# Will this change to a Trainium2 kernel pass its check?

The kernel runs 4 model parts in a row (deberta, vae, musicgen, opt350) on the 8 cores of one Trainium2 chip. It is written with Tile and Bass and kept as a source tree under src/, which a build step joins into one file. The check builds it, runs it in the instruction-level simulator with the race detector on, and compares the outputs with a reference. The source before the change passes.

## The change

~~~diff
--- a/src/common/norms.py
+++ b/src/common/norms.py
@@ -45,9 +45,10 @@
         self.env, self.x, self.tiles, self.n, self.eps, self.c, self.w = env, x, tiles, n, eps, c, w
     def _spread(self, v):
         return v.unsqueeze(1).to_broadcast([128, self.tiles, self.n])
+    def cast(self):
+        self.env.nc.scalar.copy(out=self.w[:], in_=self.x[:])
     def center(self):
         env, nc, n = self.env, self.env.nc, self.n
-        nc.scalar.copy(out=self.w[:], in_=self.x[:])
         ps = env.banks("a")[:, :n]
         for k in range(self.tiles):
             nc.tensor.matmul(ps, lhsT=env.consts.ones[:], rhs=self.w[:, k, :], start=k == 0, stop=k == self.tiles - 1)
@@ -55,19 +56,27 @@
         nc.vector.tensor_scalar_mul(mean[:], ps, 1.0 / (128 * self.tiles))
         nc.vector.tensor_tensor(out=self.c[:], in0=self.x[:], in1=self._spread(mean[:]), op=ALU.subtract)
         nc.vector.tensor_mul(out=self.w[:], in0=self.c[:], in1=self.c[:])
-    def scale(self, gain, bias, out):
+    def _each(self, v):
+        return v.unsqueeze(2).to_broadcast([128, self.tiles, self.n])
+    def root(self, gain):
         env, nc, n = self.env, self.env.nc, self.n
-        each = lambda v: v.unsqueeze(2).to_broadcast([128, self.tiles, n])
         ps = env.banks("a")[:n, 0:1]
         for k in range(self.tiles):
             nc.tensor.matmul(ps, lhsT=self.w[:, k, :], rhs=env.consts.ones[:, 0:1], start=k == 0, stop=k == self.tiles - 1)
-        v, diag = env.small((1,), F32, "cn_v")[:n], env.small((n,), F32, "cn_diag")[:n]
+        v, self.diag = env.small((1,), F32, "cn_v")[:n], env.small((n,), F32, "cn_diag")[:n]
         nc.vector.tensor_scalar(out=v, in0=ps, scalar1=1.0 / (128 * self.tiles), scalar2=self.eps, op0=ALU.mult, op1=ALU.add)
         rsqrt(env, v, 1)
-        nc.vector.tensor_mul(out=self.c[:], in0=self.c[:], in1=each(gain))
-        nc.vector.tensor_scalar_mul(diag, env.consts.identf[:n, :n], v)
+        nc.vector.tensor_mul(out=self.c[:], in0=self.c[:], in1=self._each(gain))
+        nc.vector.tensor_scalar_mul(self.diag, env.consts.identf[:n, :n], v)
+    def scale(self, bias, out):
+        env, nc, n = self.env, self.env.nc, self.n
         ps = env.banks("a")[:, :n]
-        nc.tensor.matmul(ps, lhsT=env.consts.onesf[:n, :], rhs=diag, start=True, stop=True)
+        nc.tensor.matmul(ps, lhsT=env.consts.onesf[:n, :], rhs=self.diag, start=True, stop=True)
         nc.vector.tensor_mul(out=self.c[:], in0=self.c[:], in1=self._spread(ps))
-        nc.vector.tensor_add(out=out, in0=self.c[:], in1=each(bias))
+        nc.vector.tensor_add(out=out, in0=self.c[:], in1=self._each(bias))
+    def run(self, gain, bias, out):
+        self.cast()
+        self.center()
+        self.root(gain)
+        self.scale(bias, out)
 
--- a/src/deberta/attention.py
+++ b/src/deberta/attention.py
@@ -102,9 +102,10 @@
             then()
         return store
     def store_b(ps):
-        src = forwards(ps[E:128, 0:512])
-        nc.vector.tensor_scalar_mul(send[E:128, 0:4, :], src, col(EVEN, E, 128))
-        nc.scalar.activation(out=send[E:128, 4:8, :], in_=src, func=ACT.Copy, scale=col(ODD, E, 128))
+        t = env.arena("d_qtmp")[:].rearrange("p (s t) -> p s t", s=4)[E:128]
+        nc.scalar.copy(out=t, in_=forwards(ps[E:128, 0:512]))
+        for half, mask in ((0, EVEN), (1, ODD)):
+            nc.gpsimd.tensor_scalar_mul(send[E:128, 4 * half : 4 * half + 4, :], t, col(mask, E, 128))
     def store_rest(ps):
         rows = lambda lo, hi, first, n: send_rest[lo:hi, first : first + n, :].rearrange("p s t -> p (s t)").rearrange("p (a b) -> p a b", b=128)
         nc.scalar.copy(out=rows(0, E, 0, 8), in_=forwards(ps[0:E, 0:256]))
--- a/src/deberta/mlp.py
+++ b/src/deberta/mlp.py
@@ -7,7 +7,7 @@
     def __init__(self, env, w, cols, vectors):
         self.env, self.w, self.cols, self.vectors = env, w, cols, vectors
         self.buf = lambda name: env.arena("dm_" + name)
-    def _product(self, terms, bias):
+    def _product(self, terms, bias, fill=lambda n: None):
         nc, one = self.env.nc, self.env.consts.row
         self.z, self.stats = [], RowStats(self.env, 128, 2)
         for h, at in enumerate(HALVES):
@@ -17,6 +17,8 @@
             for i, (lhs, rhs, col) in enumerate(mine):
                 out = ps[:, :384] if col is None else ps[:, col - at.start : col - at.start + 128]
                 nc.tensor.matmul(out, lhsT=lhs, rhs=rhs if col is not None else rhs[:, at], start=False, stop=i == len(mine) - 1)
+                if i % 6 == 5:
+                    fill(1)
             self.z.append(ps[:, :384])
             self.stats.add(h, ps[:, :384])
     def _normalize(self):
@@ -39,10 +41,10 @@
                     nc.tensor.matmul(ps[:, i * 128 : (i + 1) * 128], lhsT=self.w["up"][:, k, 128 * f : 128 * (f + 1)], rhs=self.x1t[:, k, :], start=k == 0, stop=k == KD - 1)
             for i, f in enumerate(range(f0, f0 + PER)):
                 nc.scalar.activation(out=self.hid[:, f, :], in_=ps[:, i * 128 : (i + 1) * 128], func=ACT.Gelu_apprx_tanh, bias=self.cols["b_up"][:, f : f + 1], scale=1.0)
-    def down(self):
+    def down(self, fill):
         terms = [(self.x1t[:, k, :], self.env.consts.ident[:], 128 * k) for k in range(KD)]
         terms += [(self.hid[:, k, :], self.w["down"][:, k, :], None) for k in range(KF)]
-        self._product(terms, 1)
+        self._product(terms, 1, fill)
         self._normalize()
     def result(self, out, ready):
         env, nc = self.env, self.env.nc
--- a/src/deberta/rest.py
+++ b/src/deberta/rest.py
@@ -13,9 +13,13 @@
         self.env.nc.vector.tensor_add(out=z[:], in0=ps[:, : KD * N].rearrange("p (k t) -> p k t", k=KD), in1=b)
     def _norm(self, z, which, out):
         norm = ColumnNorm(self.env, z, KD, N, EPS, self.buf("c"), self.buf("w"))
+        norm.cast()
+        yield ANY
         norm.center()
         yield ANY
-        norm.scale(self.cols[f"g_{which}"], self.cols[f"b_{which}"], out[:])
+        norm.root(self.cols[f"g_{which}"])
+        yield ANY
+        norm.scale(self.cols[f"b_{which}"], out[:])
     def _product(self, ps, j, terms):
         for i, (lhs, rhs) in enumerate(terms):
             self.env.nc.tensor.matmul(ps[:, N * j : N * (j + 1)], lhsT=lhs, rhs=rhs, start=i == 0, stop=i == len(terms) - 1)
--- a/src/opt350/layer.py
+++ b/src/opt350/layer.py
@@ -31,8 +31,7 @@
         nc.vector.tensor_add(out=z[:], in0=ps, in1=x[:])
         nc.vector.tensor_add(out=z[:], in0=z[:], in1=spread(self.v[bias], KD))
         n = ColumnNorm(self.env, z, KD, B, EPS, self.buf("c"), self.buf("w"))
-        n.center()
-        n.scale(self.v[f"g_{norm}"], self.v[f"b_{norm}"], out[:])
+        n.run(self.v[f"g_{norm}"], self.v[f"b_{norm}"], out[:])
     def attention(self, y2):
         env, nc = self.env, self.env.nc
         self.xt, got = self.buf("xT"), self.buf("all")
--- a/src/schedule.py
+++ b/src/schedule.py
@@ -57,8 +57,9 @@
     d.main.up()
     rest = Filler(env.tc)
     rest.add(d.rest.attention_output(d.mix_rest, d.own_rest))
+    d.main.down(rest.step)
     rest.drain()
-    d.main.down()
+    v.w.turn()
     v.share_first(d.main.t, d.cols["g_m"], d.cols["b_m"])
     rest.add(d.rest.mlp())
     d.main.result(v.xh[:, :, HALO : HALO + OWN], KC)
--- a/src/vae/layer.py
+++ b/src/vae/layer.py
@@ -15,7 +15,6 @@
     def prepare(self):
         env = self.env
         self.groups = Groups(env)
-        self.w.turn()
         self.edges, self.got = env.arena("v_edges"), env.arena("v_got1")
         env.nc.gpsimd.memset(self.edges[0:4, :], 0.0)
         self.x = Exchange(env, [self.got[:8], self.edges[0:4, :]], sems=2)
~~~

## Review

The diff moves d.main.down ahead of rest.drain, passes rest.step as fill, adds v.w.turn to the schedule and borrows the arena tile d_qtmp in store_b. Which lines of src/ set or use Filler, step, drain, turn and d_qtmp?

~~~text
$ grep -rnE 'class Filler|Filler\(|\.step\b|def step|drain\(|def turn|\.turn\(|d_qtmp|ANY\b|fill\(' src
src/opt350/layer.py:16:        self.v.turn()
src/deberta/layer.py:40:        self.heads.turn()
src/deberta/project.py:28:        self.a, self.b, self.t = env.arena("d_qa"), env.arena("d_qb"), env.arena("d_qtmp")
src/deberta/plan.py:13:    Buf("d_qtmp", (512,), F32, "d_in", "d_att"),
src/deberta/rest.py:3:from src.common.weave import ANY, PE
src/deberta/rest.py:17:        yield ANY
src/deberta/rest.py:28:        yield ANY
src/deberta/rest.py:47:        yield ANY
src/deberta/rest.py:51:        yield ANY
src/deberta/attention.py:32:    def turn(self, u, lo, hi, ps=None):
src/deberta/attention.py:74:                early = self.turn(now, 0, SPLIT, bank)
src/deberta/attention.py:90:                now.late = self.turn(now, SPLIT, RT)
src/musicgen/layer.py:24:        self.weights.cols.turn()
src/vae/layer.py:18:        self.w.turn()
src/vae/layer.py:50:        fill(1, PE)
src/vae/layer.py:63:        fill(1, PE)
src/vae/layer.py:94:        fill(2, PE)
src/vae/attention.py:24:def turn_rows(env, x, rows, which, engine=None):
src/vae/weights.py:3:from src.common.weave import ANY
src/vae/weights.py:21:    def turn_keys(self):
src/vae/weights.py:24:            yield ANY
src/vae/weights.py:30:    def turn(self):
src/vae/weights.py:31:        self.cols.turn()
src/schedule.py:58:    rest = Filler(env.tc)
src/schedule.py:60:    rest.drain()
src/schedule.py:65:    rest.step(2)
src/schedule.py:68:    v.first(rest.step)
src/schedule.py:69:    rest.step(2)
src/schedule.py:72:    v.second(rest.step)
src/schedule.py:74:    rest.step(5)
src/schedule.py:79:    v.attention(rest.step)
src/schedule.py:81:    rest.drain()
src/common/stream.py:40:    def turn(self):
src/common/weave.py:1:PE, ANY = "pe", "any"
src/common/weave.py:2:class Filler:
src/common/weave.py:7:    def step(self, n=1, kind=ANY):
src/common/weave.py:9:        while n > 0 and self.queue and (kind == ANY or self.queue[0][1] == PE):
src/common/weave.py:15:    def drain(self):
src/common/weave.py:16:        self.step(1 << 30)
~~~

The grep answered: Filler is defined in src/common/weave.py from line 2, src/schedule.py:58-81 steps it, and d_qtmp is placed at src/deberta/plan.py:13 with the labels d_in and d_att. From the src/schedule.py hunk, in which order do the phases run?

~~~text
$ cat -n src/schedule.py | sed -n '1,80p'
1	from concourse.bass import MemoryType
2	from src.common.arena import Arena, Banks
3	from src.common.consts import Consts, buffers
4	from src.common.stream import Stream
5	from src.common.weave import Filler
6	from src.deberta import layer as deberta
7	from src.deberta.config import MAIN0, T
8	from src.deberta.plan import BUFFERS as DEBERTA
9	from src.musicgen import layer as musicgen
10	from src.musicgen.plan import BUFFERS as MUSICGEN
11	from src.opt350 import layer as opt350
12	from src.opt350.plan import BUFFERS as OPT350
13	from src.stages import STAGES
14	from src.vae import layer as vae
15	from src.vae.config import HALO, KC, OWN
16	from src.vae.plan import BUFFERS as VAE
17	SMALL_SLOTS = 4
18	ARENA_BYTES = 188 * 1024
19	ROLES = {
20	    "t": (0, 1, 2),
21	    "o": (2, 1, 1),
22	    "sb": (3, 1, 1),
23	    "sa": (4, 2, 2),
24	    "a": (2, 1, 2),
25	    "g": (2, 1, 1),
26	    "r": (3, 1, 1),
27	    "m": (4, 1, 4),
28	    "w": (4, 1, 4),
29	}
30	def run_all(env):
31	    tc = env.tc
32	    with (
33	        tc.tile_pool(name="small", bufs=SMALL_SLOTS) as small,
34	        tc.tile_pool(name="arena", bufs=1) as arena,
35	        tc.tile_pool(name="banks", bufs=1, space=MemoryType.PSUM) as banks,
36	        tc.manual_schedule(),
37	    ):
38	        env.small_pool = small
39	        env.arena = Arena(env, arena, [*buffers(STAGES[0], STAGES[-1]), *DEBERTA, *VAE, *MUSICGEN, *OPT350], STAGES, ARENA_BYTES)
40	        env.banks = Banks(banks, ROLES)
41	        stages(env)
42	def stages(env):
43	    d, v, m, o = deberta.Layer(env), vae.Layer(env), musicgen.Layer(env), opt350.Layer(env)
44	    env.stream = Stream(env)
45	    d.load_first()
46	    env.consts = Consts(env)
47	    env.consts.warm(env, 8)
48	    hold = env.stream.hold
49	    d.project()
50	    d.attend()
51	    hold(d.mix_main[:])
52	    v.w.convs()
53	    v.w.projections()
54	    m.weights.outputs()
55	    d.main.attention_output(d.mix_main, d.own_main)
56	    v.prepare()
57	    d.main.up()
58	    rest = Filler(env.tc)
59	    rest.add(d.rest.attention_output(d.mix_rest, d.own_rest))
60	    rest.drain()
61	    d.main.down()
62	    v.share_first(d.main.t, d.cols["g_m"], d.cols["b_m"])
63	    rest.add(d.rest.mlp())
64	    d.main.result(v.xh[:, :, HALO : HALO + OWN], KC)
65	    rest.step(2)
66	    hold(v.got[:8])
67	    m.weights.source()
68	    v.first(rest.step)
69	    rest.step(2)
70	    hold(v.got[:8])
71	    m.weights.projections()
72	    v.second(rest.step)
73	    rest.add(v.w.turn_keys(), first=True)
74	    rest.step(5)
75	    hold(v.all[:])
76	    m.weights.mlp()
77	    o.weights.early()
78	    y0_main = d.collect(d.main)
79	    v.attention(rest.step)
80	    m.take(v.odd_rows)
~~~

Lines 42-80 gave the order: project, attend, attention_output, v.prepare, up, the drained rest, then down; lines 19-29 list roles a, o and g all beginning at 2. Hazard one: banks shared while fill runs inside the down product. From the src/deberta/mlp.py hunk, which role holds its accumulation and which lines call fill?

~~~text
$ cat -n src/deberta/mlp.py | sed -n '1,66p'
1	from src.common.env import ACT, BF
2	from src.common.norms import RowStats, gained_transpose, normalize_halves
3	from src.deberta.config import D, EPS, KD, KF
4	HALVES = (slice(0, 384), slice(384, 768))
5	PER = 4
6	class Main:
7	    def __init__(self, env, w, cols, vectors):
8	        self.env, self.w, self.cols, self.vectors = env, w, cols, vectors
9	        self.buf = lambda name: env.arena("dm_" + name)
10	    def _product(self, terms, bias):
11	        nc, one = self.env.nc, self.env.consts.row
12	        self.z, self.stats = [], RowStats(self.env, 128, 2)
13	        for h, at in enumerate(HALVES):
14	            ps = self.env.banks("a")
15	            nc.tensor.matmul(ps[:, :384], lhsT=one[0:1, :], rhs=self.vectors[0:1, bias, at], start=True, stop=False)
16	            mine = [t for t in terms if t[2] is None or at.start <= t[2] < at.stop]
17	            for i, (lhs, rhs, col) in enumerate(mine):
18	                out = ps[:, :384] if col is None else ps[:, col - at.start : col - at.start + 128]
19	                nc.tensor.matmul(out, lhsT=lhs, rhs=rhs if col is not None else rhs[:, at], start=False, stop=i == len(mine) - 1)
20	            self.z.append(ps[:, :384])
21	            self.stats.add(h, ps[:, :384])
22	    def _normalize(self):
23	        mean, rs = self.stats.finish(EPS)
24	        self.t = self.buf("t")
25	        normalize_halves(self.env, self.z, mean, rs, [self.t[:, at] for at in HALVES])
26	    def attention_output(self, mix, x):
27	        terms = [(self.env.consts.ident[:], x[:], None), *((mix[:, r, :], self.w["wo"][:, r, :], None) for r in range(8))]
28	        self._product(terms, 0)
29	        self._normalize()
30	        self.x1t = self.buf("x1T")
31	        gained_transpose(self.env, self.t, 128, KD, self.cols["g_a"], self.cols["b_a"], self.x1t)
32	    def up(self):
33	        nc = self.env.nc
34	        self.hid = self.buf("hid")
35	        for f0 in range(0, KF, PER):
36	            ps = self.env.banks("m")
37	            for i, f in enumerate(range(f0, f0 + PER)):
38	                for k in range(KD):
39	                    nc.tensor.matmul(ps[:, i * 128 : (i + 1) * 128], lhsT=self.w["up"][:, k, 128 * f : 128 * (f + 1)], rhs=self.x1t[:, k, :], start=k == 0, stop=k == KD - 1)
40	            for i, f in enumerate(range(f0, f0 + PER)):
41	                nc.scalar.activation(out=self.hid[:, f, :], in_=ps[:, i * 128 : (i + 1) * 128], func=ACT.Gelu_apprx_tanh, bias=self.cols["b_up"][:, f : f + 1], scale=1.0)
42	    def down(self):
43	        terms = [(self.x1t[:, k, :], self.env.consts.ident[:], 128 * k) for k in range(KD)]
44	        terms += [(self.hid[:, k, :], self.w["down"][:, k, :], None) for k in range(KF)]
45	        self._product(terms, 1)
46	        self._normalize()
47	    def result(self, out, ready):
48	        env, nc = self.env, self.env.nc
49	        gained_transpose(env, self.t[:, 128 * ready :], 128, KD - ready, self.cols["g_m"][:, ready:], self.cols["b_m"][:, ready:], out[:, ready:])
50	        ps = env.banks("t", BF, D)
51	        for k in range(KD):
52	            nc.tensor.transpose(ps[:, 128 * k : 128 * (k + 1)], out[:, k, :], env.consts.ident[:])
53	        self.y = self.buf("y")
54	        nc.scalar.copy(out=self.y[:], in_=ps[:])
~~~

The same schedule lines also show d.rest.attention_output and d.rest.mlp queued in one Filler, and rest.drain at line 60 before down. From the src/deberta/rest.py hunk, which pieces does attention_output yield, which bank roles do they take, and which arena buffers and shared values do they touch?

~~~text
$ cat -n src/deberta/rest.py | sed -n '1,60p'
1	from src.common.env import ACT, ALU, BF
2	from src.common.norms import ColumnNorm
3	from src.common.weave import ANY, PE
4	from src.deberta.config import D, EPS, KD, KF, OWN_REST
5	N = OWN_REST
6	def at(j):
7	    return slice(128 * j, 128 * (j + 1))
8	class Rest:
9	    def __init__(self, env, w, cols):
10	        self.env, self.w, self.cols, self.buf = env, w, cols, lambda n: env.arena(f"dr_{n}")
11	    def _evacuate(self, ps, z, bias):
12	        b = self.cols[bias].unsqueeze(2).to_broadcast([128, KD, N])
13	        self.env.nc.vector.tensor_add(out=z[:], in0=ps[:, : KD * N].rearrange("p (k t) -> p k t", k=KD), in1=b)
14	    def _norm(self, z, which, out):
15	        norm = ColumnNorm(self.env, z, KD, N, EPS, self.buf("c"), self.buf("w"))
16	        norm.center()
17	        yield ANY
18	        norm.scale(self.cols[f"g_{which}"], self.cols[f"b_{which}"], out[:])
19	    def _product(self, ps, j, terms):
20	        for i, (lhs, rhs) in enumerate(terms):
21	            self.env.nc.tensor.matmul(ps[:, N * j : N * (j + 1)], lhsT=lhs, rhs=rhs, start=i == 0, stop=i == len(terms) - 1)
22	    def attention_output(self, mix, x):
23	        w, ident, ps = self.w["wo"], self.env.consts.ident, self.env.banks("r")
24	        for j in range(KD):
25	            if j % 2 == 0:
26	                yield PE
27	            self._product(ps, j, [(x[:N, at(j)], ident[:N, :N]), *((w[:, r, at(j)], mix[:, r, :]) for r in range(8))])
28	        yield ANY
29	        z, self.x1 = self.buf("z"), self.buf("x1T")
30	        self._evacuate(ps, z, "b_o")
31	        yield from self._norm(z, "a", self.x1)
32	    def mlp(self):
33	        env, nc, x1, hid = self.env, self.env.nc, self.x1, self.buf("hid")
34	        for f0 in range(0, KF, 4):
35	            yield PE
36	            ps = env.banks("m")
37	            for i in range(4):
38	                for k in range(KD):
39	                    nc.tensor.matmul(ps[:, N * i : N * (i + 1)], lhsT=self.w["up"][:, k, at(f0 + i)], rhs=x1[:, k, :], start=k == 0, stop=k == KD - 1)
40	            for i in range(4):
41	                f = f0 + i
42	                nc.scalar.activation(out=hid[:, f, :], in_=ps[:, N * i : N * (i + 1)], func=ACT.Gelu_apprx_tanh, bias=self.cols["b_up"][:, f : f + 1], scale=1.0)
43	        ps = env.banks("r")
44	        for j in range(KD):
45	            yield PE
46	            self._product(ps, j, [(env.consts.ident[:], x1[:, j, :]), *((self.w["down"][:, k, at(j)], hid[:, k, :]) for k in range(KF))])
47	        yield ANY
48	        z, yt = self.buf("z"), self.buf("yT")
49	        self._evacuate(ps, z, "b_down")
50	        yield from self._norm(z, "m", yt)
51	        yield ANY
52	        ps = env.banks("t", BF, D)
53	        for k in range(KD):
54	            nc.tensor.transpose(ps[:N, at(k)], yt[:, k, :], env.consts.ident[:])
55	        self.y = self.buf("y")
56	        nc.vector.tensor_copy(out=self.y[:N, :], in_=ps[:N, :])
~~~

rest.py showed three PE pieces, an ANY piece with the evacuation, then the norm, and attention_output takes role r; mlp.py showed _product keeping one role a tile per half until _normalize, and no fill calls yet. ColumnNorm also takes role a in the diff. From the Filler name in src/schedule.py, where does a piece run?

~~~text
$ grep -rnE '^' src/common/weave.py
1:PE, ANY = "pe", "any"
2:class Filler:
3:    def __init__(self, tc):
4:        self.tc, self.queue, self.kind = tc, [], None
5:    def add(self, pieces, first=False):
6:        self.queue.insert(0 if first else len(self.queue), [pieces, next(pieces)])
7:    def step(self, n=1, kind=ANY):
8:        self.tc.no_sync_barrier()
9:        while n > 0 and self.queue and (kind == ANY or self.queue[0][1] == PE):
10:            n -= 1
11:            self.queue[0][1] = next(self.queue[0][0], None)
12:            if self.queue[0][1] is None:
13:                self.queue.pop(0)
14:        self.tc.no_sync_barrier()
15:    def drain(self):
16:        self.step(1 << 30)
~~~

The same lines left open how Banks treats a role whose earlier tile is still to be read, since src/schedule.py:19-29 gives only three numbers a role. From the import of Arena and Banks at src/schedule.py:2, how does src/common/arena.py turn the three numbers into a pool slot?

~~~text
$ cat -n src/common/arena.py | sed -n '1,80p'
1	from concourse import mybir
2	from src.common.env import F32
3	ALIGN = 32
4	class Buf:
5	    def __init__(self, name, cols, dtype, first, last, bufs=1):
6	        self.name, self.cols, self.dtype, self.bufs = name, tuple(cols), dtype, bufs
7	        self.first, self.last = first, last
8	        n = mybir.dt.size(dtype)
9	        for c in self.cols:
10	            n *= c
11	        self.slot = -(-n // ALIGN) * ALIGN
12	        self.size = self.slot * bufs
13	def place(bufs, stages, limit):
14	    at = {s: i for i, s in enumerate(stages)}
15	    span = {b.name: (at[b.first], at[b.last]) for b in bufs}
16	    assert len(span) == len(bufs), "two buffers share a name"
17	    order = sorted(bufs, key=lambda b: (-(b.size * (1 + span[b.name][1] - span[b.name][0])), -b.size, b.name))
18	    placed, offsets = [], {}
19	    for b in order:
20	        lo, hi = span[b.name]
21	        busy = sorted((o, o + n) for o, n, l, h in placed if l <= hi and lo <= h)
22	        offset = 0
23	        for a, z in busy:
24	            if a - offset >= b.size:
25	                break
26	            offset = max(offset, z)
27	        assert offset + b.size <= limit, f"no room for {b.name}: {b.size} bytes from {offset}, limit {limit}"
28	        placed.append((offset, b.size, lo, hi))
29	        offsets[b.name] = offset
30	    return offsets
31	def peaks(bufs, stages):
32	    at = {s: i for i, s in enumerate(stages)}
33	    return {s: sum(b.size for b in bufs if at[b.first] <= i <= at[b.last]) for i, s in enumerate(stages)}
34	class Arena:
35	    def __init__(self, env, pool, bufs, stages, limit):
36	        self.pool, self.env = pool, env
37	        self.bufs = {b.name: b for b in bufs}
38	        self.offsets = place(bufs, stages, limit)
39	        self.top = max(self.offsets[b.name] + b.size for b in bufs)
40	    def __call__(self, name):
41	        b = self.bufs[name]
42	        return self.pool.tile([128, *b.cols], b.dtype, name=name, offset=self.offsets[name], bufs=b.bufs)
43	class Banks:
44	    BANK = 2048
45	    def __init__(self, pool, roles):
46	        self.pool, self.roles = pool, roles
47	    def __call__(self, role, dtype=F32, cols=None):
48	        first, width, slots = self.roles[role]
49	        cols = cols or width * self.BANK // mybir.dt.size(dtype)
50	        return self.pool.tile([128, cols], dtype, name=f"ps_{role}", tag=f"ps_{role}", offset=first * self.BANK, bufs=slots)
~~~

Line 50 of src/common/arena.py puts role a in a two-slot tag from bank 2, role r in one slot at bank 3; src/common/weave.py:6 runs to the first yield at add, step one piece each. Hazard two: a filled center asks for a third role-a tile. From KF and KD in src/deberta/mlp.py and these roles, which lines set KF and KD, and who takes a or r?

~~~text
$ grep -rnE '^K[DF]\b|^D\b|^D,|KF\b.*=|KD\b.*= |banks\("(a|r|o|g|sb)"|banks\([a-z]|ps_bank' src
src/opt350/config.py:2:KD = D // 128
src/opt350/config.py:4:KF = OWN_FF // 128
src/opt350/layer.py:25:        ps = self.env.banks("a")
src/opt350/layer.py:55:        nc.vector.tensor_add(out=up[:], in0=self._tiles("up", self.x1, KD, KF), in1=spread(self.v["b_up"], KF))
src/opt350/attention.py:40:    s = env.banks("a")
src/opt350/attention.py:52:    tp = env.banks("a")
src/opt350/attention.py:61:    pl = env.banks("a")
src/deberta/config.py:2:KD, KF, RT = D // 128, FF // 128, T // 128
src/deberta/mlp.py:14:            ps = self.env.banks("a")
src/deberta/rest.py:23:        w, ident, ps = self.w["wo"], self.env.consts.ident, self.env.banks("r")
src/deberta/rest.py:43:        ps = env.banks("r")
src/deberta/attention.py:14:        ps = self.env.banks(role)
src/deberta/attention.py:39:            self.acc = self.env.banks("o")
src/musicgen/config.py:2:KD, KM = D // 128, DM // 128
src/musicgen/config.py:4:KF = OWN_FF // 128
src/musicgen/layer.py:52:        banks = [env.banks("a") for _ in HALVES]
src/vae/groups.py:25:        ps = env.banks("g")
src/vae/groups.py:38:        ps = env.banks("g")
src/vae/attention.py:50:    nc, ident, pt, o = env.nc, env.consts.ident, env.arena("v_pT"), env.banks("g")
src/common/norms.py:51:        ps = env.banks("a")[:, :n]
src/common/norms.py:61:        ps = env.banks("a")[:n, 0:1]
src/common/norms.py:69:        ps = env.banks("a")[:, :n]
~~~

The grep gave KD = D // 128 and KF = FF // 128 at src/deberta/config.py:2 but not their values; takers of a in the two phases at stake are src/deberta/mlp.py:14 and src/common/norms.py:51, 61 and 69, and of r src/deberta/rest.py:23. From that file, what are D and FF, which set how many pieces each half would fill?

~~~text
$ cat -n src/deberta/config.py | sed -n '1,20p'
1	T, D, E, FF = 1280, 768, 64, 3072
2	KD, KF, RT = D // 128, FF // 128, T // 128
3	EPS = 1e-05
4	SCALE = 0.125
5	MAIN0, MAIN, REST = 256, 1024, 256
6	OWN_MAIN, OWN_REST = 128, 32
7	BIAS_W = 2559
~~~

The grep gave the takers of role a and of role r, and src/common/norms.py holds the reader of the two main halves, since src/deberta/mlp.py:25 hands self.z to normalize_halves. From that import and the first hunk, which lines read the statistics and both halves, and after which matmuls of which half can those reads come?

~~~text
$ cat -n src/common/norms.py | sed -n '1,75p'
1	from src.common.env import ACT, ALU, BF, F32
2	def rsqrt(env, v, cols, out=None):
3	    half = env.consts.minus_half[: v.shape[0], :].to_broadcast([v.shape[0], cols])
4	    env.nc.gpsimd.tensor_tensor(out=v if out is None else out, in0=v, in1=half, op=ALU.pow)
5	    return v if out is None else out
6	class RowStats:
7	    def __init__(self, env, rows, parts):
8	        self.env, self.rows = env, rows
9	        self.st = env.small((parts, 6), F32, "ln_st")
10	    def add(self, i, x):
11	        self.env.nc.vector.bn_stats(out=self.st[: self.rows, i, :], in_=x)
12	    def finish(self, eps):
13	        env, n = self.env, self.rows
14	        mv = env.small((2,), F32, "ln_mv")
15	        env.nc.vector.bn_aggr(out=mv[:n, :], in_=self.st[:n, :, :])
16	        v = env.small((1,), F32, "ln_v")
17	        env.nc.vector.tensor_scalar_add(v[:n, :], mv[:n, 1:2], eps)
18	        return mv[:n, 0:1], rsqrt(env, v[:n, :], 1)
19	def normalize(env, x, mean, rs, out):
20	    env.nc.vector.tensor_scalar(out=out, in0=x, scalar1=mean, scalar2=rs, op0=ALU.subtract, op1=ALU.mult)
21	def normalize_halves(env, halves, mean, rs, outs):
22	    rows = mean.shape[0]
23	    shift = env.small((1,), F32, "ln_shift")[:rows]
24	    env.nc.vector.scalar_tensor_tensor(out=shift, in0=mean, scalar=-1.0, in1=rs, op0=ALU.mult, op1=ALU.mult)
25	    normalize(env, halves[0], mean, rs, outs[0])
26	    env.nc.scalar.activation(out=outs[1], in_=halves[1], func=ACT.Identity, bias=shift, scale=rs)
27	def gained_transpose(env, t, rows, tiles, gain, bias, out, times=1):
28	    nc = env.nc
29	    cut = (3 * tiles + 4) // 5 if times == 1 else tiles // 2
30	    parts = [(env.banks("t", BF, n * rows), lo, n) for lo, n in ((0, cut), (cut, tiles - cut))]
31	    for ps, lo, n in parts:
32	        for k in range(n):
33	            nc.tensor.transpose(ps[:, k * rows : (k + 1) * rows], t[:rows, 128 * (lo + k) : 128 * (lo + k + 1)], env.consts.ident[:rows, :rows])
34	    for part, (ps, lo, n) in enumerate(parts):
35	        for rep in range(times):
36	            for k in range(n):
37	                i = tiles * rep + lo + k
38	                src, g, b = ps[:, k * rows : (k + 1) * rows], gain[:, i : i + 1], bias[:, i : i + 1]
39	                if part:
40	                    nc.scalar.activation(out=out[:, i, :], in_=src, func=ACT.Identity, bias=b, scale=g)
41	                else:
42	                    nc.vector.tensor_scalar(out=out[:, i, :], in0=src, scalar1=g, scalar2=b, op0=ALU.mult, op1=ALU.add)
43	class ColumnNorm:
44	    def __init__(self, env, x, tiles, n, eps, c, w):
45	        self.env, self.x, self.tiles, self.n, self.eps, self.c, self.w = env, x, tiles, n, eps, c, w
46	    def _spread(self, v):
47	        return v.unsqueeze(1).to_broadcast([128, self.tiles, self.n])
48	    def center(self):
49	        env, nc, n = self.env, self.env.nc, self.n
50	        nc.scalar.copy(out=self.w[:], in_=self.x[:])
51	        ps = env.banks("a")[:, :n]
52	        for k in range(self.tiles):
53	            nc.tensor.matmul(ps, lhsT=env.consts.ones[:], rhs=self.w[:, k, :], start=k == 0, stop=k == self.tiles - 1)
54	        mean = env.small((n,), F32, "cn_mean")
55	        nc.vector.tensor_scalar_mul(mean[:], ps, 1.0 / (128 * self.tiles))
56	        nc.vector.tensor_tensor(out=self.c[:], in0=self.x[:], in1=self._spread(mean[:]), op=ALU.subtract)
57	        nc.vector.tensor_mul(out=self.w[:], in0=self.c[:], in1=self.c[:])
58	    def scale(self, gain, bias, out):
59	        env, nc, n = self.env, self.env.nc, self.n
60	        each = lambda v: v.unsqueeze(2).to_broadcast([128, self.tiles, n])
61	        ps = env.banks("a")[:n, 0:1]
62	        for k in range(self.tiles):
63	            nc.tensor.matmul(ps, lhsT=self.w[:, k, :], rhs=env.consts.ones[:, 0:1], start=k == 0, stop=k == self.tiles - 1)
64	        v, diag = env.small((1,), F32, "cn_v")[:n], env.small((n,), F32, "cn_diag")[:n]
65	        nc.vector.tensor_scalar(out=v, in0=ps, scalar1=1.0 / (128 * self.tiles), scalar2=self.eps, op0=ALU.mult, op1=ALU.add)
66	        rsqrt(env, v, 1)
67	        nc.vector.tensor_mul(out=self.c[:], in0=self.c[:], in1=each(gain))
68	        nc.vector.tensor_scalar_mul(diag, env.consts.identf[:n, :n], v)
69	        ps = env.banks("a")[:, :n]
70	        nc.tensor.matmul(ps, lhsT=env.consts.onesf[:n, :], rhs=diag, start=True, stop=True)
71	        nc.vector.tensor_mul(out=self.c[:], in0=self.c[:], in1=self._spread(ps))
72	        nc.vector.tensor_add(out=out, in0=self.c[:], in1=each(bias))
~~~

src/common/arena.py:50 requests each role's tile with an offset, a tag and a slot count, and its lines did not show what a third request of a two-slot tag does while the first tile is still to be read. From the pool.tile and tile_pool names printed there and in src/schedule.py, which library lines decide the rotation, the release and overlapping tags?

~~~text
$ grep -rnE 'rotat|releas.*(slot|tile|tag)|overlap.*(tag|tile|pool|offset)|slot.*(wait|free|releas)|manual_schedule|deadlock' docs
(library or docs, not printed)
~~~

src/deberta/config.py gives KF 24, so a half has 3 + 24 terms and fills at i = 5, 11, 17, 23; piece five, center, falls in half two. The docs grep pointed to docs/trainium-docs/programming-models/02-tile.md lines 48, 184, 206: in a manual_schedule region each listed engine, or every engine if none is listed, keeps its written order; where tiles placed with offset= overlap, a tile's first write is held until whatever was written there before has been used for the last time; and where nothing but an instruction written after it on its own engine can free the slot an instruction asks for, the build ends in a deadlock. What exactly do these lines say of slots?

~~~text
$ cat -n docs/trainium-docs/programming-models/02-tile.md | sed -n '182,240p'
(library or docs, not printed)
~~~

src/common/norms.py:25-26 read both halves only with mean and rs, which finish at lines 12-18 forms from both halves' bn_stats. The d_qtmp loan in store_b is a third hazard: plan.py:13 ends that tile at d_att. From the attention.py hunk, which batch is store_b the store of?

~~~text
$ cat -n src/deberta/attention.py | sed -n '60,125p'
60	                u.slot, u.end = i, (units, store) if i == len(units) - 1 else None
61	                flat.append(u)
62	        get = lambda i: flat[i] if 0 <= i < len(flat) else None
63	        for i in range(-2, len(flat) + 2):
64	            ahead, following, now, behind = get(i + 2), get(i + 1), get(i), get(i - 1)
65	            if now:
66	                self.weights(now)
67	            if following:
68	                self.minimum(following)
69	            if ahead:
70	                self.scores(ahead, 0)
71	            if now or ending:
72	                bank = env.banks("t", BF)
73	            if now:
74	                early = self.turn(now, 0, SPLIT, bank)
75	            if ending:
76	                done = self.finish(bank, *ending[:2])
77	            if now:
78	                nc.vector.tensor_copy(out=now.pt[:, : 128 * SPLIT], in_=early)
79	            if ahead:
80	                self.scores(ahead, 1)
81	            if i in meanwhile:
82	                meanwhile[i]()
83	            if behind:
84	                nc.scalar.copy(out=behind.pt[:, 128 * SPLIT :], in_=behind.late)
85	                self.product(behind)
86	            if ending:
87	                ending[2](done)
88	                ending = None
89	            if now:
90	                now.late = self.turn(now, SPLIT, RT)
91	            if behind and behind.end:
92	                units, store = behind.end
93	                ending = (self.divide(len(units)), units, store)
94	def forwards(x):
95	    return x.rearrange("p (a b) -> p a b", b=128)[:, :, ::-1]
96	def batches(env, q, tables, send, send_rest, sent):
97	    ta, tb, tr = (tables[n] for n in "abr")
98	    nc, col = env.nc, env.consts.col
99	    def store_a(first, then=lambda: None):
100	        def store(ps):
101	            nc.scalar.copy(out=send[0:E, first : first + 4, :], in_=forwards(ps[0:E, 0:512]))
102	            then()
103	        return store
104	    def store_b(ps):
105	        src = forwards(ps[E:128, 0:512])
106	        nc.vector.tensor_scalar_mul(send[E:128, 0:4, :], src, col(EVEN, E, 128))
107	        nc.scalar.activation(out=send[E:128, 4:8, :], in_=src, func=ACT.Copy, scale=col(ODD, E, 128))
108	    def store_rest(ps):
109	        rows = lambda lo, hi, first, n: send_rest[lo:hi, first : first + n, :].rearrange("p s t -> p (s t)").rearrange("p (a b) -> p a b", b=128)
110	        nc.scalar.copy(out=rows(0, E, 0, 8), in_=forwards(ps[0:E, 0:256]))
111	        for half, mask in ((0, EVEN), (1, ODD)):
112	            nc.vector.tensor_scalar_mul(rows(E, 128, 4 * half, 4), forwards(ps[E:128, 256:384]), col(mask, E, 128))
113	    a = [Unit(0, q.a[:, MAIN0 + 128 * k : MAIN0 + 128 * (k + 1)], ta[:, 896 - 128 * k : 896 - 128 * k + T]) for k in range(8)]
114	    b = [Unit(1, q.b[:, 128 * k : 128 * (k + 1)], tb[:, 384 - 128 * k : 384 - 128 * k + T]) for k in range(4)]
115	    rest = [Unit(0, q.a[:, 128 * k : 128 * (k + 1)], ta[:, 1152 - 128 * k : 1152 - 128 * k + T]) for k in range(2)]
116	    return [(a[0:4], store_a(0)), (b, store_b), (a[4:8], store_a(4, sent)), ([*rest, Unit(1, q.b[:, 512:640], tr[:, 0:T])], store_rest)]
~~~

The page showed that a manual region without engines= keeps each engine's written order, and that the build ends in a deadlock where nothing but an instruction written after it on its own engine can free the slot an instruction asks for; attention.py showed store_b as the store of batch b, not every holder of d_qtmp, so that loan stays open, as does v.w.turn's new place. The center piece asks a third role-a tile inside half two. Does the build refuse that order as a cycle of waits?

## Verdict

1. The change runs d.rest.attention_output inside d.main.down, one piece at i % 6 == 5. Before, rest.drain (src/schedule.py:60) finished it before down took its banks.
2. KD is 6 and KF 24 (src/deberta/config.py:1-2), so each half has 3 + 24 = 27 terms and calls fill at i = 5, 11, 17, 23: four times. By rest.py:22-31 and weave.py:6, half one runs three PE pieces and the evacuation with cast; half two's first fill, at i = 5, is center.
3. Role a has two slots, banks 2 and 3 (schedule.py:24, arena.py:48-50). Both halves hold them until normalize_halves (norms.py:25-26), which needs statistics of both halves (mlp.py:21, norms.py:12-18). center (norms.py:51-53) asks a third tile for PE matmuls.
4. manual_schedule (schedule.py:36), given no engines=, fixes each engine's written order. center's matmuls need a slot freed only after normalization; that needs half two's last matmuls, written behind center on PE. This cycle weighs most and should fire: the documented "Deadlock detected!".
5. Role r's bank 3 overlaps role a's second slot. Whether half one takes bank 3, the first-slot choice, was not read, but either way the build should stop.
6. Open, weighed lower: d_qtmp's loan in store_b (plan.py:13 allows it through d_att) and the later v.w.turn. Neither removes the cycle.

Forecast: deadlock.

## The check

~~~text
tile_stack_deberta_vae_musicgen_opt350.py: 37 modules, 1796 lines
E   concourse.bass_interp.DeadlockException: Deadlock detected!
E   Tile ps_a_1547 (needed by I-1548, InstMatmult from src/common/norms.py:54) is waiting for a slot of tag 'ps_a' (without tag= or offset=, a tile's tag is its name) of pool 'banks' (bufs=2); all of that tag's slots are held by ps_a_1440, ps_a_1538.
E   If the tiles on a line above must be live at the same time, raise bufs= for their tag or give some of them another tag.
E   If tiles on the same bytes must be live at the same time, give one of them other bytes, for example with offset= or a larger ring window.
Core 0 deadlocked waiting for tile slot ps_a_1547 (space=PSUM, bytes=262144, tag=Some("ps_a_banks_101")) in I-1548
(cores stuck: [0]; every core's waits and its program are in check.log)
1 failed
~~~

## Finding the cause

The build did refuse the order: ps_a_1547, needed by src/common/norms.py:54, the first matmul of center, waits for a role-a slot while both are held. The cure likely needs a bank outside role a for the norm inside down. From that message, which lines of the changed src/schedule.py run near down?

~~~text
$ cat -n src/schedule.py | sed -n '48,107p'
48	    hold = env.stream.hold
49	    d.project()
50	    d.attend()
51	    hold(d.mix_main[:])
52	    v.w.convs()
53	    v.w.projections()
54	    m.weights.outputs()
55	    d.main.attention_output(d.mix_main, d.own_main)
56	    v.prepare()
57	    d.main.up()
58	    rest = Filler(env.tc)
59	    rest.add(d.rest.attention_output(d.mix_rest, d.own_rest))
60	    d.main.down(rest.step)
61	    rest.drain()
62	    v.w.turn()
63	    v.share_first(d.main.t, d.cols["g_m"], d.cols["b_m"])
64	    rest.add(d.rest.mlp())
65	    d.main.result(v.xh[:, :, HALO : HALO + OWN], KC)
66	    rest.step(2)
67	    hold(v.got[:8])
68	    m.weights.source()
69	    v.first(rest.step)
70	    rest.step(2)
71	    hold(v.got[:8])
72	    m.weights.projections()
73	    v.second(rest.step)
74	    rest.add(v.w.turn_keys(), first=True)
75	    rest.step(5)
76	    hold(v.all[:])
77	    m.weights.mlp()
78	    o.weights.early()
79	    y0_main = d.collect(d.main)
80	    v.attention(rest.step)
81	    m.take(v.odd_rows)
82	    rest.drain()
83	    v.all_rows()
84	    y0_main.store()
85	    m.source()
86	    hold(m.got[:])
87	    o.weights.output()
88	    m.self_attention(9)
89	    y0_rest = d.collect(d.rest)
90	    hold(m.all[:])
91	    o.weights.mlp()
92	    m.cross_attention(9)
93	    y0_rest.store()
94	    y1_all = v.collect()
95	    m.mlp_first()
96	    o.keys()
97	    y1_all.store()
98	    y2 = m.mlp_second()
99	    o.attention(y2)
100	    m.store()
101	    o.mlp()
~~~

The same message says both slots of ps_a are held, and it names another tag as one remedy if those tiles must be live together. Role m begins at bank 4 with four slots and up uses it at src/deberta/mlp.py:36 before the change. Which lines of src/ take a bank of any role, and so who lies on banks 4 to 7 or 0 to 1 around down?

~~~text
$ grep -rnE 'banks\(|ColumnNorm\(|role' src
src/opt350/layer.py:25:        ps = self.env.banks("a")
src/opt350/layer.py:33:        n = ColumnNorm(self.env, z, KD, B, EPS, self.buf("c"), self.buf("w"))
src/opt350/layer.py:39:        ps = env.banks("t", BF, D)
src/opt350/layer.py:62:        ps = env.banks("t", BF, D)
src/opt350/attention.py:8:        ps = env.banks("t", BF, 8 * S)
src/opt350/attention.py:33:    ps = env.banks("m")
src/opt350/attention.py:40:    s = env.banks("a")
src/opt350/attention.py:52:    tp = env.banks("a")
src/opt350/attention.py:56:    o = env.banks("m")
src/opt350/attention.py:61:    pl = env.banks("a")
src/deberta/mlp.py:14:            ps = self.env.banks("a")
src/deberta/mlp.py:38:            ps = self.env.banks("m")
src/deberta/mlp.py:52:        ps = env.banks("t", BF, D)
src/deberta/project.py:6:    ps = env.banks("t", BF, D)
src/deberta/project.py:11:    ps = env.banks("m")
src/deberta/project.py:62:        ps = self.env.banks("m")
src/deberta/rest.py:15:        norm = ColumnNorm(self.env, z, KD, N, EPS, self.buf("c"), self.buf("w"))
src/deberta/rest.py:27:        w, ident, ps = self.w["wo"], self.env.consts.ident, self.env.banks("r")
src/deberta/rest.py:40:            ps = env.banks("m")
src/deberta/rest.py:47:        ps = env.banks("r")
src/deberta/rest.py:56:        ps = env.banks("t", BF, D)
src/deberta/attention.py:13:        at, n, role = PARTS[part]
src/deberta/attention.py:14:        ps = self.env.banks(role)
src/deberta/attention.py:33:        ps = ps if ps is not None else self.env.banks("t", BF)
src/deberta/attention.py:39:            self.acc = self.env.banks("o")
src/deberta/attention.py:72:                bank = env.banks("t", BF)
src/musicgen/layer.py:52:        banks = [env.banks("a") for _ in HALVES]
src/musicgen/layer.py:90:            ps = env.banks("m")
src/vae/layer.py:37:        ps = env.banks("t", BF, 4 * KC)
src/vae/layer.py:99:        ps = env.banks("t", BF, C)
src/vae/layer.py:105:        ps = env.banks("t", BF, C)
src/vae/groups.py:25:        ps = env.banks("g")
src/vae/groups.py:38:        ps = env.banks("g")
src/vae/conv.py:3:    banks = [env.banks("m") for _ in range(KC)]
src/vae/attention.py:26:        ps = env.banks("t", BF, C)
src/vae/attention.py:38:        ps = env.banks("m")
src/vae/attention.py:50:    nc, ident, pt, o = env.nc, env.consts.ident, env.arena("v_pT"), env.banks("g")
src/vae/attention.py:52:        ps = env.banks("t", BF, 512)
src/vae/attention.py:65:        ps = env.banks("t", BF, 256)
src/vae/weights.py:25:            ps = env.banks("t", BF, C)
(58 lines in all)
~~~

The message shows nothing of v.w.turn, whose new place after down stayed open in the review. From the src/vae/layer.py hunk and the schedule, what do prepare, share_first and first read from v.w, and where do they call fill?

~~~text
$ cat -n src/vae/layer.py | sed -n '1,70p'
1	from src.common.consts import LEFT_OK, RIGHT_OK
2	from src.common.env import ACT, ALU, BF, F32
3	from src.common.exchange import Collect, Exchange
4	from src.common.norms import gained_transpose
5	from src.common.weave import PE
6	from src.vae.attention import attend, queries, transposed_product, turn_rows, weights
7	from src.vae.config import C, HALO, KC, OWN
8	from src.vae.conv import convolve
9	from src.vae.groups import Groups, Silu
10	from src.vae.weights import Weights
11	class Layer:
12	    def __init__(self, env):
13	        self.env = env
14	        self.w = Weights(env)
15	    def prepare(self):
16	        env = self.env
17	        self.groups = Groups(env)
18	        self.edges, self.got = env.arena("v_edges"), env.arena("v_got1")
19	        env.nc.gpsimd.memset(self.edges[0:4, :], 0.0)
20	        self.x = Exchange(env, [self.got[:8], self.edges[0:4, :]], sems=2)
21	        self.ends = (env.consts.col(LEFT_OK), env.consts.col(RIGHT_OK))
22	    def _share(self, x, n, slot=0):
23	        out = self.env.arena(f"v_out{n}")
24	        self.groups.moments(x, out)
25	        self.x.gather(self.got[:8], out[:8, :], slot)
26	    def share_first(self, t, gain, bias):
27	        env = self.env
28	        self.gain, self.bias = gain, bias
29	        self.xh = env.arena("v_xh")
30	        self.own = self.xh[:, 0:KC, HALO : HALO + OWN]
31	        self.x.neighbours(self.edges[0:4, :], t[0:2, 0:C], t[OWN - 2 : OWN, 0:C], 1)
32	        gained_transpose(env, t, OWN, KC, gain, bias, self.own)
33	        self._share(self.own, 1)
34	        self.x.close()
35	    def _halo(self):
36	        env, nc = self.env, self.env.nc
37	        ps = env.banks("t", BF, 4 * KC)
38	        for k in range(KC):
39	            nc.tensor.transpose(ps[:, 4 * k : 4 * (k + 1)], self.edges[0:4, 128 * k : 128 * (k + 1)], env.consts.ident[:4, :4])
40	        m = env.small((KC, 4), F32, "halo")
41	        spread = lambda v, n: v[:, 0:KC].unsqueeze(2).to_broadcast([128, KC, n])
42	        nc.vector.tensor_mul(out=m[:], in0=ps[:].rearrange("p (k c) -> p k c", c=4), in1=spread(self.gain, 4))
43	        for src, at in ((0, 0), (2, OWN + HALO)):
44	            nc.vector.tensor_add(out=self.xh[:, 0:KC, at : at + 2], in0=m[:, :, src : src + 2], in1=spread(self.bias, 2))
45	    def first(self, fill):
46	        env, nc, half = self.env, self.env.nc, self.w.half
47	        self._halo()
48	        a, b = self.groups.scale_shift(self.got, half["g_r1"], half["b_r1"])
49	        fill(1, PE)
50	        self.got = env.arena("v_got2")
51	        self.x = Exchange(env, [self.got[:8]])
52	        self.y = env.arena("v_y1")
53	        silu = Silu(env, self.xh[:, 0:KC], a, b, env.arena("v_h1"), OWN + 4)
54	        env.consts.warm(env, 4)
55	        silu.start(2, self.ends)
56	        convolve(env, self.w.taps[0], silu, OWN + 2, lambda o, ps: nc.scalar.activation(out=self.y[:, o, :], in_=ps, func=ACT.Identity, bias=self.w.first[:, o : o + 1], scale=1.0))
57	        self._share(self.y[:, :, 1 : 1 + OWN], 2)
58	        self.x.close()
59	    def second(self, fill):
60	        env, nc, c, half = self.env, self.env.nc, self.w.cols, self.w.half
61	        a, b = self.groups.scale_shift(self.got, half["g_r2"], half["b_r2"])
62	        fill(1, PE)
63	        self.got, self.all = env.arena("v_got3"), env.arena("v_all")
64	        self.x = Exchange(env, [self.got[:8], self.all[:]], sems=3)
65	        self.x2, xb = env.arena("v_x2"), env.arena("v_x2b")
66	        silu = Silu(env, self.y, a, b, env.arena("v_h2"), OWN + 2)
67	        env.consts.warm(env, 4)
68	        silu.start(1, self.ends)
69	        nc.scalar.preload_act_table(ACT.Exp)
70	        def evacuate(o, ps):
~~~

The review left the overlap rule of docs/trainium-docs/programming-models/02-tile.md:48 only partly printed, and roles share banks by offset. From the docs grep that pointed to that line, what does a tile's first write wait for when an overlapping tile of another tag is live?

~~~text
$ cat -n docs/trainium-docs/programming-models/02-tile.md | sed -n '40,56p'
(library or docs, not printed)
~~~

prepare no longer turns the columns and first reads v.w.half at src/vae/layer.py:46, after the new turn; by line 48 of the page, where tiles placed with offset= overlap, a tile's first write is held until whatever was written there before has been used for the last time. From the Buf lists printed at src/deberta/plan.py:13, which lifetimes do the d_ buffers have?

~~~text
$ grep -rnE 'STAGES =|"(d_|dm_|dr_|v_(cols|raw|vec|small|rows|half|c)|d_att|cn_)|Buf\("v_|Buf\(f' src
src/opt350/plan.py:8:    *(Buf(f"o_w_{n}", (KD, 128), BF, "v3", "o1") for n in "qkv"),
src/opt350/plan.py:19:    *(Buf(f"o_{n}", (B,), F32, "o1", "o1") for n in ("qT", "kn", "vn", "new")),
src/opt350/plan.py:23:    *(Buf(f"o_{n}", (S + 1,), F32, "o1", "o1") for n in ("p", "pn")),
src/stages.py:1:STAGES = ("d_in", "d_att", "d_mlp", "v1", "v2", "v3", "m1", "m2", "m3", "o1", "o2")
src/deberta/layer.py:31:        xt = env.arena("d_xT")
src/deberta/layer.py:67:        send, send_rest = env.arena("d_send"), env.arena("d_send_rest")
src/deberta/layer.py:68:        self.mix_main, self.mix_rest = env.arena("d_mix"), env.arena("d_mix_rest")
src/deberta/inputs.py:15:        t = self.env.arena("d_x")
src/deberta/inputs.py:24:        t = self.env.arena(f"d_w{name}")
src/deberta/inputs.py:30:        c = Columns(self.env, "d_vec1", 2)
src/deberta/inputs.py:38:        t = self.env.arena("d_bv")
src/deberta/inputs.py:48:        t = self.env.arena(f"d_bias_{name}")
src/deberta/inputs.py:55:        main, rest = self.env.arena("d_own"), self.env.arena("d_own_rest")
src/deberta/inputs.py:62:        t = self.env.arena("d_wo")
src/deberta/inputs.py:72:        c, rows = Columns(env, "d_vec2", 60), env.arena("d_rows")
src/deberta/inputs.py:79:        up, down = self.env.arena("d_up"), self.env.arena("d_down")
src/deberta/mlp.py:9:        self.buf = lambda name: env.arena("dm_" + name)
src/deberta/project.py:20:        self.t = env.arena("d_kT")
src/deberta/project.py:28:        self.a, self.b, self.t = env.arena("d_qa"), env.arena("d_qb"), env.arena("d_qtmp")
src/deberta/project.py:31:        self.neg, self.pick = env.arena("d_neg"), env.arena("d_pick")
src/deberta/project.py:59:        self.v = env.arena("d_v")
src/deberta/plan.py:6:    Buf("d_x", (2, D), BF, "d_in", "d_in", 6),
src/deberta/plan.py:7:    Buf("d_xT", (KD, T), BF, "d_in", "d_att"),
src/deberta/plan.py:8:    *(Buf(f"d_w{n}", (KD, 192), BF, "d_in", "d_in") for n in "kv"),
src/deberta/plan.py:9:    Buf("d_wq", (KD, 192), BF, "d_in", "d_att"),
src/deberta/plan.py:10:    Buf("d_vec1", (128,), BF, "d_in", "d_in"),
src/deberta/plan.py:11:    Buf("d_vec1T", (2,), F32, "d_in", "d_in"),
src/deberta/plan.py:12:    Buf("d_bv", (128,), BF, "d_in", "d_in"),
src/deberta/plan.py:13:    Buf("d_qtmp", (512,), F32, "d_in", "d_att"),
src/deberta/plan.py:14:    Buf("d_neg", (1,), F32, "d_in", "d_att"),
src/deberta/plan.py:15:    Buf("d_pick", (2,), F32, "d_in", "d_att"),
src/deberta/plan.py:16:    Buf("d_kT", (T,), BF, "d_in", "d_att"),
src/deberta/plan.py:17:    Buf("d_qa", (T,), BF, "d_in", "d_att"),
src/deberta/plan.py:18:    Buf("d_qb", (640,), BF, "d_in", "d_att"),
src/deberta/plan.py:19:    Buf("d_v", (RT, 2, 65), BF, "d_in", "d_att"),
src/deberta/plan.py:20:    *(Buf(f"d_bias_{n}", (w,), BF, "d_in", "d_att") for n, w in (("a", WA), ("b", WB), ("r", WR))),
src/deberta/plan.py:21:    Buf("d_s", (T,), F32, "d_att", "d_att", 2),
src/deberta/plan.py:22:    Buf("d_p", (T,), BF, "d_att", "d_att", 2),
src/deberta/plan.py:23:    Buf("d_pT", (T,), BF, "d_att", "d_att", 2),
src/deberta/plan.py:24:    Buf("d_mixn", (4, 64), BF, "d_att", "d_att", 2),
(111 lines in all)
~~~

The grep of roles showed src/vae/weights.py:25 on role t and no role a there. From v.w.turn in the schedule, which staged tiles does turn read, and which does it write?

~~~text
$ cat -n src/vae/weights.py | sed -n '1,60p'
1	from src.common.env import BF
2	from src.common.stream import Columns, rows_first
3	from src.common.weave import ANY
4	from src.vae.config import C, KC
5	VECTORS = ("g_r1", "b_r1", "b_c1c", "time", "g_r2", "b_r2", "b_c2c", "g_at", "b_at", "b_q", "b_v", "b_o")
6	class Weights:
7	    def __init__(self, env):
8	        self.env, self.ins = env, env.layer_inputs("vae_")
9	    def convs(self):
10	        env, ins = self.env, self.ins
11	        load = lambda c, j: rows_first(env, f"v_w_c{c}_{j}", ins[f"w_c{c}"][j])
12	        self.taps = [[load(1, j) for j in range(3)]]
13	        self.cols = Columns(env, "v_vec", 52)
14	        for n in VECTORS:
15	            self.cols.add(n, ins[n][0] if n == "time" else ins[n])
16	        self.cols.load()
17	        self.taps.append([load(2, j) for j in range(3)])
18	    def projections(self):
19	        env, ins = self.env, self.ins
20	        self.w = {n: rows_first(env, f"v_w_{n}", ins[f"w_{n}"]) for n in "kqvo"}
21	    def turn_keys(self):
22	        env, t = self.env, self.env.arena("v_w_kT")
23	        for e in range(KC):
24	            yield ANY
25	            ps = env.banks("t", BF, C)
26	            for k in range(KC):
27	                env.nc.tensor.transpose(ps[:, 128 * k : 128 * (k + 1)], self.w["k"][:, k, 128 * e : 128 * (e + 1)], env.consts.ident[:])
28	            env.nc.vector.tensor_copy(out=t[:, e, :], in_=ps[:])
29	        self.w["kT"] = t
30	    def turn(self):
31	        self.cols.turn()
32	        t, self.half = self.env.arena("v_half"), {}
33	        for i, n in enumerate(("g_r1", "b_r1", "g_r2", "b_r2")):
34	            self.half[n] = t[:, KC * i : KC * (i + 1)]
35	            self.env.nc.vector.tensor_scalar_mul(self.half[n], self.cols[n], 0.5)
36	        self.first = self.env.arena("v_first")
37	        self.env.nc.vector.tensor_add(out=self.first[:], in0=self.cols["b_c1c"], in1=self.cols["time"])
~~~

The first grep placed the columns' turn at src/common/stream.py:40. From that line, which staging tile does it read, which engine copies its result, and what does it take from the banks?

~~~text
$ cat -n src/common/stream.py | sed -n '1,75p'
1	from src.common.env import BF
2	RING = 24
3	class Stream:
4	    def __init__(self, env):
5	        self.env = env
6	        self.sems = [env.tc.alloc_semaphore(f"load_{i}") for i in range(RING)]
7	        self.count = 0
8	    def load(self, tiles, copies, queue=None):
9	        env = self.env
10	        sem = self.sems[self.count % RING]
11	        self.count += 1
12	        queue = queue or env.nc.sync
13	        with env.tc.tile_critical(name=f"load{self.count}", done={(sem, 16 * len(copies)): list(tiles)}):
14	            for out, in_ in copies:
15	                queue.dma_start(out=out, in_=in_).then_inc(sem, 16)
16	    def hold(self, t):
17	        sync = self.env.nc.sync
18	        sync.keepalive_nop([sync.lower_ap(t)])
19	def rows_first(env, name, ap, queue=None):
20	    t = env.arena(name)
21	    env.stream.load([t], [(t[:], ap.rearrange("(k p) n -> p k n", p=128))], queue)
22	    return t
23	class Columns:
24	    def __init__(self, env, name, rows):
25	        self.env, self.name, self.rows, self.at, self.used = env, name, rows, {}, 0
26	        self.tile, self.copies = env.arena(name), []
27	    def add(self, key, vec):
28	        n = vec.shape[0] // 128
29	        self.at[key] = (self.used, n)
30	        self.copies.append((self.tile[self.used : self.used + n, :], vec.rearrange("(k p) -> k p", p=128)))
31	        self.used += n
32	        assert self.used <= self.rows
33	    def add_halves(self, key, first, second):
34	        self.at[key] = (self.used, 1)
35	        for h, vec in enumerate((first, second)):
36	            self.copies.append((self.tile[self.used : self.used + 1, 64 * h : 64 * (h + 1)], vec.unsqueeze(0)))
37	        self.used += 1
38	    def load(self, queue=None):
39	        self.env.stream.load([self.tile], self.copies, queue)
40	    def turn(self):
41	        env, n = self.env, self.used
42	        ps = env.banks("t", BF, 128)
43	        env.nc.tensor.transpose(ps[:, :n], self.tile[:n, :], env.consts.ident[:n, :n])
44	        self.t = env.arena(self.name + "T")
45	        env.nc.vector.tensor_copy(out=self.t[:, :n], in_=ps[:, :n])
46	    def __getitem__(self, key):
47	        lo, n = self.at[key]
48	        return self.t[:, lo : lo + n]
~~~

v.w.turn takes role t and writes v_vecT, v_half and v_first from v_vec; those lines showed no role-a wait. The printed ROLES put t alone on banks 0 and 1, and m on banks 4 to 7 beside sa and w. For the rest norm inside down, which lines of the source use roles w, sa and sb by name, and which of these could lie over m?

~~~text
$ grep -rnE '"(w|sa|sb)"[,)]|PARTS|convolve\(|banks\("w|"w":|bank\(' src
src/opt350/layer.py:33:        n = ColumnNorm(self.env, z, KD, B, EPS, self.buf("c"), self.buf("w"))
src/deberta/plan.py:41:    *(Buf(f"dr_{n}", (KD, OWN_REST), t, "d_mlp", "v3") for n, t in (("z", F32), ("c", F32), ("w", BF), ("x1T", BF), ("yT", BF))),
src/deberta/rest.py:15:        norm = ColumnNorm(self.env, z, KD, N, EPS, self.buf("c"), self.buf("w"))
src/deberta/attention.py:4:PARTS = ((0, 1024, "sa"), (1024, 256, "sb"))
src/deberta/attention.py:13:        at, n, role = PARTS[part]
src/deberta/attention.py:22:        for (at, n, _), ps in zip(PARTS, u.ps):
src/vae/layer.py:56:        convolve(env, self.w.taps[0], silu, OWN + 2, lambda o, ps: nc.scalar.activation(out=self.y[:, o, :], in_=ps, func=ACT.Identity, bias=self.w.first[:, o : o + 1], scale=1.0))
src/vae/layer.py:73:        convolve(env, self.w.taps[1], silu, OWN, evacuate)
src/vae/conv.py:2:def convolve(env, taps, silu, width, evacuate):
src/schedule.py:28:    "w": (4, 1, 4),
src/common/consts.py:45:        ps = env.banks("w")
~~~

The earlier grep of Buf lists was cut before the dr, dm and vae entries, so the dm and vae lifetimes stay open. From src/deberta/plan.py and the arena names in src/deberta/rest.py, in which stages do dr_z, dr_c, dr_w and dr_x1T lie while down runs?

~~~text
$ grep -rnE 'Buf\(f?"(dm_|dr_|d_mix|d_own|d_rows|d_vec2)' src/deberta/plan.py
24:    Buf("d_mixn", (4, 64), BF, "d_att", "d_att", 2),
27:    Buf("d_mix", (8, OWN_MAIN), BF, "d_att", "d_mlp"),
28:    Buf("d_mix_rest", (8, OWN_REST), BF, "d_att", "d_mlp"),
29:    Buf("d_own", (D,), BF, "d_in", "d_mlp"),
30:    Buf("d_own_rest", (D,), BF, "d_in", "d_mlp"),
34:    Buf("d_vec2", (128,), BF, "d_in", "d_att"),
35:    Buf("d_vec2T", (60,), F32, "d_att", "v3"),
36:    Buf("d_rows", (2, D), BF, "d_in", "d_mlp"),
37:    Buf("dm_t", (D,), BF, "d_mlp", "v1"),
38:    Buf("dm_x1T", (KD, OWN_MAIN), BF, "d_mlp", "d_mlp"),
39:    Buf("dm_hid", (KF, OWN_MAIN), BF, "d_mlp", "d_mlp"),
40:    Buf("dm_y", (D,), BF, "v1", "v3"),
41:    *(Buf(f"dr_{n}", (KD, OWN_REST), t, "d_mlp", "v3") for n, t in (("z", F32), ("c", F32), ("w", BF), ("x1T", BF), ("yT", BF))),
42:    Buf("dr_hid", (KF, OWN_REST), BF, "v1", "v3"),
43:    Buf("dr_y", (D,), BF, "v2", "m1"),
~~~

src/vae/weights.py and src/common/stream.py:44 gave the tiles v_vec, v_vecT, v_half and v_first for the moved turn, and their lifetimes are still open. From src/vae/plan.py, named at src/schedule.py:16, in which stages do these tiles lie?

~~~text
$ grep -rnE 'v_vec|v_half|v_first|v_edges|v_got1|v_xh' src/vae/plan.py
5:    Buf("v_vec", (128,), BF, "d_att", "d_mlp"),
6:    Buf("v_vecT", (52,), F32, "d_mlp", "v3"),
11:    Buf("v_half", (4 * KC,), F32, "d_mlp", "v3"),
12:    Buf("v_first", (KC,), F32, "d_mlp", "v3"),
15:    Buf("v_xh", (KC + 2, OWN + 4), BF, "d_mlp", "v2"),
19:    Buf("v_edges", (C,), BF, "d_mlp", "v1"),
~~~

The rest norm on role m stays open. A narrower cure moves the two down halves instead, at the bank request of _product (src/deberta/mlp.py:14 before the change), since of its two callers there only down hands it bias 1. Does the kernel build and pass with those halves on role m?

The scheduler stops at ps_a_1547, the tile of center's first matmul (src/common/norms.py:54), with the two ps_a slots held by ps_a_1440 and ps_a_1538. In down each half has 3 + 24 = 27 terms and fills at i = 5, 11, 17, 23. Four pieces run in half one: three products, then evacuation with cast. The fifth, center, runs in half two at i = 5 while both halves hold role a. normalize_halves frees them only after half two's statistics, whose last matmuls stand behind center on PE in the manual order. d.main.down(rest.step) set it off, together with fill(1) in _product. Role m has four slots on banks 4 to 7; up's Gelu reads stand before down in the written order and wait for nothing in it.

~~~diff
--- a/src/deberta/mlp.py
+++ b/src/deberta/mlp.py
@@ -11,7 +11,7 @@
         nc, one = self.env.nc, self.env.consts.row
         self.z, self.stats = [], RowStats(self.env, 128, 2)
         for h, at in enumerate(HALVES):
-            ps = self.env.banks("a")
+            ps = self.env.banks("m" if bias else "a")
             nc.tensor.matmul(ps[:, :384], lhsT=one[0:1, :], rhs=self.vectors[0:1, bias, at], start=True, stop=False)
             mine = [t for t in terms if t[2] is None or at.start <= t[2] < at.stop]
             for i, (lhs, rhs, col) in enumerate(mine):
~~~

The build likely gets past src/common/norms.py:54, since center, root and scale inside down then find role a free while both halves of down lie on role m. The kernel likely passes; the d_qtmp loan in store_b was not read to its end and is the remaining doubt.

~~~text
tile_stack_deberta_vae_musicgen_opt350.py: 37 modules, 1796 lines
Relative error of output 0 in the simulator: 3.900e-03
Relative error of output 1 in the simulator: 4.738e-03
Relative error of output 2 in the simulator: 5.710e-03
Relative error of output 3 in the simulator: 1.149e-02
1 passed
~~~

## Why

The change lets _product in src/deberta/mlp.py call fill during down, so pieces of the rest's attention_output run among its matmuls. Half one's four fill calls run three product pieces and the evacuation with cast; half two's first runs center. There center requests a role-a tile while both ps_a slots hold down's halves. normalize_halves reads them only after half two's statistics, which need PE matmuls written behind center's inside manual_schedule (src/schedule.py:36). Tile's scheduler stopped the build at src/common/norms.py:54: ps_a_1547 waited on the slots held by ps_a_1440 and ps_a_1538. Moving only down's halves to role m let the kernel pass. In these runs, requesting a role-a tile while both slots held halves normalized only after matmuls written later failed; draining the rest before down, or placing down's halves on role m, held.

Read before the verdict: src/schedule.py:1-80, src/deberta/mlp.py:1-66, src/deberta/rest.py:1-60, src/common/arena.py:1-80, src/deberta/config.py:1-20, src/common/norms.py:1-75, docs/trainium-docs/programming-models/02-tile.md:182-240, src/deberta/attention.py:60-125.
